# Will this change to a Trainium2 kernel pass its check?

The kernel runs 3 model parts in a row (fnetb, mingru, cerebras) on the 8 cores of one Trainium2 chip. It is written with Tile and Bass and kept as a source tree under src/, which a build step joins into one file. The check builds it, runs it in the instruction-level simulator with the race detector on, and compares the outputs with a reference. The source before the change passes.

## The change

~~~diff
--- a/src/common/exchange.py
+++ b/src/common/exchange.py
@@ -9,8 +9,12 @@
 class Exchange:
     def __init__(self, env):
         self.env = env
+        self.turn = 0
     @contextmanager
     def open(self, dst, stream=None):
+        if stream is None:
+            self.turn += 1
+            stream = f"turn_{self.turn % 2}"
         with self.env.tc.collective(replica_groups=GROUP, alternate_barrier_sems=True, shared_outs=[dst], sems=1,
                                     stream=stream) as cc:
             yield Port(self.env, cc, dst)
--- a/src/common/stream.py
+++ b/src/common/stream.py
@@ -1,6 +1,6 @@
 from src.common.env import P
 from src.common.ordering import wait_for
-FIRST_DEPTH, DEPTH = 8, 3
+FIRST_DEPTH, DEPTH = 8, 6
 class Stream:
     def __init__(self, env):
         self.env = env
--- a/src/mingru/recurrence.py
+++ b/src/mingru/recurrence.py
@@ -39,14 +39,19 @@
         ps = project(env, w_y, c, slice(0, 2), c % 4)
         env.nc.scalar.activation(side[:, c], ps[:], ACT.Silu)
     env.put(side=side)
+def weigh_scans(env):
+    nc = env.nc
+    side, local, prefix = env.get("side", "local", "prefix")
+    for c in range(INNER_BLOCKS):
+        nc.vector.tensor_tensor(prefix[:, c], prefix[:, c], side[:, c], ALU.mult)
+        engine = nc.gpsimd if c % 2 else nc.vector
+        engine.tensor_tensor(local[:, c], local[:, c], side[:, c], ALU.mult)
 def finish_scans(env):
-    nc = env.nc
-    local, prefix, start, side = env.get("local", "prefix", "start", "side")
+    local, prefix, start = env.get("local", "prefix", "start")
     trail = env.arena.take("mingru.trail")
     for slot in (OTHER, OWN):
         for c in range(INNER_BLOCKS):
-            state = local[:, c, slot, :]
-            nc.vector.scalar_tensor_tensor(state, prefix[:, c, slot, :], start[:, slot, c : c + 1], state, ALU.mult, ALU.add)
-            nc.gpsimd.tensor_tensor(trail[:, c, slot, :], state, side[:, c, slot, :], ALU.mult)
+            env.nc.vector.scalar_tensor_tensor(trail[:, c, slot, :], prefix[:, c, slot, :], start[:, slot, c : c + 1],
+                                               local[:, c, slot, :], ALU.mult, ALU.add)
     env.put(trail=trail)
 
--- a/src/schedule.py
+++ b/src/schedule.py
@@ -20,7 +20,7 @@
 from src.mingru import norms as mingru_norms
 from src.mingru.chain import share_ends, start_states
 from src.mingru.out_proj import out_proj
-from src.mingru.recurrence import finish_scans, local_scans, side_branch
+from src.mingru.recurrence import finish_scans, local_scans, side_branch, weigh_scans
 def keys_in(first, last):
     return lambda env: load_keys(env, range(first, last))
 def keys_turned(first, engines):
@@ -39,30 +39,36 @@
     ("f.mix_time", mix_time),
     ("f.columns", widen_columns),
     ("f.mix_width", mix_width),
+    ("c.load", keys_in(0, 4)),
     ("f.norm_a", norm_a),
     ("f.rows", fnetb_loads.spread_rows),
     ("f.up", fnetb_block.up),
     ("f.down", fnetb_block.down),
+    ("c.keys", keys_turned(0, "aaaaaa")),
     ("f.norm_b", norm_b),
     ("hold", hold("f.sums")),
-    ("c.load", keys_in(0, 4)),
     ("m.load", mingru_loads.load_side_and_out),
+    ("c.load", keys_in(4, 7)),
+    ("m.load", mingru_loads.load_gate_up),
+    ("m.load", mingru_loads.load_down),
     ("m.norm_a", mingru_norms.norm_a),
-    ("m.load", mingru_loads.load_gate_up),
     ("m.place", lambda env: env.consts.spread_place(7)),
     ("m.scans", local_scans),
     ("m.share_ends", share_ends),
     ("m.side", side_branch),
-    ("c.keys", keys_turned(0, "aaaa")),
+    ("m.weigh", weigh_scans),
+    ("c.keys", keys_turned(6, "aaaa")),
     ("m.start", start_states),
     ("m.finish", finish_scans),
+    ("c.load", keys_in(7, 8)),
     ("m.out", out_proj),
-    ("c.keys", keys_turned(4, "aaaa")),
     ("hold", hold("m.sums")),
-    ("m.load", mingru_loads.load_down),
-    ("c.load", keys_in(4, 7)),
     ("c.load", cerebras_loads.load_qkv),
+    ("c.load", values_in(0)),
+    ("c.keys", keys_turned(10, "aaaaa")),
     ("m.norm_m", mingru_norms.norm_m),
+    ("c.load", keys_in(8, 10)),
+    ("c.load", values_in(1)),
     ("f.store", lambda env: store_tokens(env, 0, env.get("y0")[:])),
     ("m.gate_up", mingru_block.gate_up),
     ("c.clear", clear_spread),
@@ -70,18 +76,14 @@
     ("c.bias", cerebras_loads.spread_bias_down),
     ("m.down", mingru_block.down),
     ("c.clear", cerebras_norms.clear_slots),
-    ("c.keys", keys_turned(8, "adadad")),
+    ("c.hand_over", hand_over),
+    ("c.keys", keys_turned(15, "adada")),
     ("hold", hold("y1")),
-    ("c.load", keys_in(7, 10)),
-    ("c.load", values_in(0)),
-    ("c.hand_over", hand_over),
-    ("c.keys", keys_turned(14, "adadad")),
     ("c.load", keys_in(10, 12)),
-    ("c.keys", keys_turned(20, "adad")),
-    ("c.load", values_in(1)),
+    ("c.load", cerebras_loads.load_up),
+    ("c.load", cerebras_loads.load_out),
+    ("c.keys", keys_turned(20, "dada")),
     ("c.load", values_in(2)),
-    ("c.load", cerebras_loads.load_out),
-    ("c.load", cerebras_loads.load_up),
     ("c.norm_a", cerebras_norms.norm_a),
     ("c.query", query),
     ("c.query", spread_query),
~~~

## Review

The diff raises DEPTH from 3 to 6 in src/common/stream.py, adds a turn-based stream name in src/common/exchange.py, and moves key loads earlier. This grep asks where DEPTH, Exchange streams, the trail, local, prefix and side tiles, and the arena placements are set.

~~~text
$ grep -rnE 'DEPTH|stream|mingru\.(trail|side|local|prefix)|"(trail|side|local|prefix)"|\.open\(|def hold|def take|def load_keys|def keys_turned' src
src/main.py:8:from src.common.stream import Stream
src/main.py:21:        env.stream = Stream(env)
src/schedule.py:26:def keys_turned(first, engines):
src/schedule.py:30:def hold(mark):
src/schedule.py:31:    return lambda env: env.stream.hold(mark)
src/schedule.py:34:    ("short", lambda env: env.stream.shorten()),
src/common/halves.py:9:    with env.exchange.open(theirs[:]) as port:
src/common/outputs.py:6:    with env.exchange.open(box[:, :, :], "store") as port:
src/common/outputs.py:12:    with env.exchange.open(box[:], "store") as port:
src/common/arena.py:28:    def take(self, name, copy=0, parts=P):
src/common/arena.py:34:    def take_all(self, name):
src/common/stream.py:3:FIRST_DEPTH, DEPTH = 8, 3
src/common/stream.py:7:        self.ring = [env.tc.alloc_semaphore(f"stream_{i}") for i in range(FIRST_DEPTH)]
src/common/stream.py:9:        self.depth = FIRST_DEPTH
src/common/stream.py:12:        self.depth = DEPTH
src/common/stream.py:13:    def hold(self, mark):
src/common/stream.py:23:            wait_for(self.env, section, self.holder, "the stream is held")
src/common/env.py:13:        self.arena = self.consts = self.exchange = self.stream = None
src/common/exchange.py:13:    def open(self, dst, stream=None):
src/common/exchange.py:15:                                    stream=stream) as cc:
src/fnetb/norm_a.py:8:    with env.exchange.open(x1[:, OTHER, :]) as port:
src/fnetb/loads.py:4:    take, ins, stream = env.arena.take, env.ins, env.stream
src/fnetb/loads.py:6:    stream.load(time, [(time[:, i, :], ins[name][:, :]) for i, name in enumerate(("fnetb_cos_t", "fnetb_sin_t"))])
src/fnetb/loads.py:9:        stream.load(tile, [(tile[:], rows[:, 2 * i : 2 * i + 2, :])])
src/fnetb/loads.py:12:        stream.load(tile, [(tile[:, j], rows[j][:, 2 * i : 2 * i + 2, :]) for j in range(2)])
src/fnetb/loads.py:16:    env.stream.rows(w_up, "fnetb_w_m0up", 1)
src/fnetb/loads.py:20:    env.stream.rows(w_down, "fnetb_w_m0down", 3)
src/mingru/chain.py:9:    local, prefix = env.get("local", "prefix")
src/mingru/chain.py:12:    with env.exchange.open(all_ends[:]) as port:
src/mingru/plan.py:14:    "prefix": ("val", 12288, SCAN, F32),
src/mingru/plan.py:15:    "side": ("val", 18432, SCAN, BF16),
src/mingru/plan.py:16:    "trail": ("val", 21504, SCAN, BF16),
src/mingru/recurrence.py:14:    keep, feed, prefix = take("mingru.keep"), take("mingru.feed"), take("mingru.prefix")
src/mingru/recurrence.py:37:    side, w_y = env.arena.take("mingru.side"), env.get("mingru_w_y")
src/mingru/recurrence.py:44:    local, prefix, start, side = env.get("local", "prefix", "start", "side")
src/mingru/recurrence.py:45:    trail = env.arena.take("mingru.trail")
src/mingru/out_proj.py:5:    y0, trail, w_o = env.get("y0", "trail", "mingru_w_o")
src/mingru/loads.py:3:    env.stream.rows(tile, f"mingru_{source}", step)
src/mingru/norms.py:7:    with env.exchange.open(h[:, OTHER, :]) as port:
src/cerebras/mix.py:23:    with env.exchange.open(every[:]) as port:
(50 lines in all)
~~~

The grep showed the ring of FIRST_DEPTH semaphores at src/common/stream.py:7, the depth at lines 9 and 12, the hold at 13 and its wait at 23, and placements in src/mingru/plan.py. This read asks how depth indexes the ring.

~~~text
$ cat -n src/common/stream.py | sed -n '1,50p'
1	from src.common.env import P
2	from src.common.ordering import wait_for
3	FIRST_DEPTH, DEPTH = 8, 3
4	class Stream:
5	    def __init__(self, env):
6	        self.env = env
7	        self.ring = [env.tc.alloc_semaphore(f"stream_{i}") for i in range(FIRST_DEPTH)]
8	        self.turn = 0
9	        self.depth = FIRST_DEPTH
10	        self.holder = None
11	    def shorten(self):
12	        self.depth = DEPTH
13	    def hold(self, mark):
14	        self.holder = self.env.marks[mark]
15	    def load(self, tile, pieces):
16	        tc, sem = self.env.tc, self.ring[self.turn % self.depth]
17	        self.turn += 1
18	        with tc.tile_critical(done={(sem, 16 * len(pieces)): [tile[:]]}):
19	            section = tc.active_crit_inst
20	            for out, in_ in pieces:
21	                self.env.nc.sync.dma_start(out=out, in_=in_).then_inc(sem, 16)
22	        if self.holder is not None:
23	            wait_for(self.env, section, self.holder, "the stream is held")
24	            self.holder = None
25	    def rows(self, tile, name, step, source=None):
26	        source = self.env.ins[name] if source is None else source
27	        rows = source.rearrange("(p k) n -> p k n", p=P)
28	        for k in range(0, tile.shape[1], step):
29	            self.load(tile, [(tile[:, k : k + step, :], rows[:, k : k + step, :])])
~~~

src/common/stream.py:16-24 showed that a load takes ring semaphore turn modulo depth, issues on the sync queue, and that a hold adds a wait to one load only. src/schedule.py is in the diff; this read asks where loads stood relative to holds before the change, and what follows.

~~~text
$ cat -n src/schedule.py | sed -n '19,98p'
19	from src.mingru import loads as mingru_loads
20	from src.mingru import norms as mingru_norms
21	from src.mingru.chain import share_ends, start_states
22	from src.mingru.out_proj import out_proj
23	from src.mingru.recurrence import finish_scans, local_scans, side_branch
24	def keys_in(first, last):
25	    return lambda env: load_keys(env, range(first, last))
26	def keys_turned(first, engines):
27	    return lambda env: turn_keys(env, range(first, first + len(engines)), engines)
28	def values_in(chunk):
29	    return lambda env: load_values(env, chunk)
30	def hold(mark):
31	    return lambda env: env.stream.hold(mark)
32	STAGES = (
33	    ("f.load", fnetb_loads.load_transform),
34	    ("short", lambda env: env.stream.shorten()),
35	    ("f.load", fnetb_loads.load_up),
36	    ("f.load", fnetb_loads.load_down),
37	    ("m.load", mingru_loads.load_gates),
38	    ("f.turn", turn_time),
39	    ("f.mix_time", mix_time),
40	    ("f.columns", widen_columns),
41	    ("f.mix_width", mix_width),
42	    ("f.norm_a", norm_a),
43	    ("f.rows", fnetb_loads.spread_rows),
44	    ("f.up", fnetb_block.up),
45	    ("f.down", fnetb_block.down),
46	    ("f.norm_b", norm_b),
47	    ("hold", hold("f.sums")),
48	    ("c.load", keys_in(0, 4)),
49	    ("m.load", mingru_loads.load_side_and_out),
50	    ("m.norm_a", mingru_norms.norm_a),
51	    ("m.load", mingru_loads.load_gate_up),
52	    ("m.place", lambda env: env.consts.spread_place(7)),
53	    ("m.scans", local_scans),
54	    ("m.share_ends", share_ends),
55	    ("m.side", side_branch),
56	    ("c.keys", keys_turned(0, "aaaa")),
57	    ("m.start", start_states),
58	    ("m.finish", finish_scans),
59	    ("m.out", out_proj),
60	    ("c.keys", keys_turned(4, "aaaa")),
61	    ("hold", hold("m.sums")),
62	    ("m.load", mingru_loads.load_down),
63	    ("c.load", keys_in(4, 7)),
64	    ("c.load", cerebras_loads.load_qkv),
65	    ("m.norm_m", mingru_norms.norm_m),
66	    ("f.store", lambda env: store_tokens(env, 0, env.get("y0")[:])),
67	    ("m.gate_up", mingru_block.gate_up),
68	    ("c.clear", clear_spread),
69	    ("c.bias", cerebras_loads.pick_biases),
70	    ("c.bias", cerebras_loads.spread_bias_down),
71	    ("m.down", mingru_block.down),
72	    ("c.clear", cerebras_norms.clear_slots),
73	    ("c.keys", keys_turned(8, "adadad")),
74	    ("hold", hold("y1")),
75	    ("c.load", keys_in(7, 10)),
76	    ("c.load", values_in(0)),
77	    ("c.hand_over", hand_over),
78	    ("c.keys", keys_turned(14, "adadad")),
79	    ("c.load", keys_in(10, 12)),
80	    ("c.keys", keys_turned(20, "adad")),
81	    ("c.load", values_in(1)),
82	    ("c.load", values_in(2)),
83	    ("c.load", cerebras_loads.load_out),
84	    ("c.load", cerebras_loads.load_up),
85	    ("c.norm_a", cerebras_norms.norm_a),
86	    ("c.query", query),
87	    ("c.query", spread_query),
88	    ("c.scores", scores),
89	    ("c.key", key),
90	    ("c.new", new_scores),
91	    ("c.value", value),
92	    ("c.load", cerebras_loads.load_down),
93	    ("c.softmax", softmax),
94	    ("c.weights", spread_weights),
95	    ("c.mix", mix),
96	    ("c.out", cerebras_out),
97	    ("m.store", lambda env: store_tokens(env, 1, env.get("y1")[:])),
98	    ("c.norm_m", cerebras_norms.norm_m),
~~~

The first grep pointed to src/mingru/plan.py:14-16 with tile offsets inside the region named val. This grep asks what offset, shape and region each planned tile has across the plan files, for the keys, values, loads and mingru scans.

~~~text
$ grep -rnE '"[a-z_0-9.]+": ?\(|^[A-Z_]+ ?(,|=)|^PLAN|REGION' src
src/main.py:14:PLANS = {"const": CONST_PLAN, "fnetb": FNETB_PLAN, "mingru": MINGRU_PLAN, "cerebras": CEREBRAS_PLAN}
src/schedule.py:32:STAGES = (
src/common/halves.py:2:CHUNK = 384
src/common/halves.py:3:WIDTH = 2 * CHUNK
src/common/halves.py:4:OWN, OTHER = 0, 1
src/common/arena.py:4:ZONES = {
src/common/arena.py:5:    "const": (0, 8192),
src/common/arena.py:6:    "key": (8192, 49152),
src/common/arena.py:7:    "val": (57344, 49152),
src/common/arena.py:8:    "wa": (106496, 36864),
src/common/arena.py:9:    "wb": (143360, 36864),
src/common/arena.py:10:    "act": (180224, 30720),
src/common/arena.py:12:BANK_BYTES = 2048
src/common/arena.py:13:BANKS = 8
src/common/arena.py:14:SIZE = {BF16: 2, F32: 4}
src/common/stream.py:3:FIRST_DEPTH, DEPTH = 8, 3
src/common/consts.py:6:BEFORE, NOT_BEFORE, ODD, EVEN = 0, 3, 6, 7
src/common/consts.py:7:PLAN = {
src/common/consts.py:8:    "ident": ("const", 0, [P], BF16),
src/common/consts.py:9:    "ident32": ("const", 256, [P], F32),
src/common/consts.py:10:    "ones": ("const", 768, [P], BF16),
src/common/consts.py:11:    "place_row": ("const", 1024, [9], F32),
src/common/consts.py:12:    "columns": ("const", 1088, [count(COLUMNS)], F32),
src/common/consts.py:13:    "rows": ("const", 1536, [sum(n for _, n in ROWS)], BF16),
src/common/consts.py:14:    "minus_half": ("const", 7520, [1], F32),
src/common/consts.py:15:    "place_short": ("const", 7552, [9], BF16),
src/common/consts.py:16:    "place": ("const", 7584, [9], F32),
src/common/consts.py:17:    "short_columns": ("act", 0, [count(COLUMNS)], BF16),
src/common/consts.py:18:    "heads": ("act", 29440, [P], BF16),
src/common/consts.py:19:    "early_rows": ("act", 12288, [sum(n for _, n in EARLY_ROWS)], BF16),
src/common/vectors.py:3:COLUMNS = (
src/common/vectors.py:9:ROWS = (
src/common/vectors.py:12:HEADS = ("cerebras_b_q", "cerebras_b_k")
src/common/vectors.py:13:EARLY_ROWS = (("fnetb_g_b0", 768), ("fnetb_b_b0", 768))
src/common/env.py:5:ALU = mybir.AluOpType
src/common/env.py:6:ACT = mybir.ActivationFunctionType
src/common/env.py:7:CORES = 8
src/common/env.py:8:P = 128
src/common/exchange.py:5:GROUP = [list(range(CORES))]
src/common/exchange.py:6:ARMS = 128
(207 lines in all)
~~~

The grep showed the zones at src/common/arena.py:4-10 but cut off before the family plans; the schedule read showed the old loads held by f.sums, m.sums and y1. This grep asks for the offset and shape of each tile that lies in a zone.

~~~text
$ grep -rnE '\("(key|val|wa|wb|act)", |^[A-Z_]+(, [A-Z_]+)* = .*\[' src
src/common/consts.py:17:    "short_columns": ("act", 0, [count(COLUMNS)], BF16),
src/common/consts.py:18:    "heads": ("act", 29440, [P], BF16),
src/common/consts.py:19:    "early_rows": ("act", 12288, [sum(n for _, n in EARLY_ROWS)], BF16),
src/common/exchange.py:5:GROUP = [list(range(CORES))]
src/fnetb/plan.py:4:    "x": ("key", 0, [2, WIDTH], BF16, 4),
src/fnetb/plan.py:5:    "width": ("key", 12288, [2, 2, WIDTH], BF16, 3),
src/fnetb/plan.py:6:    "time": ("key", 30720, [2, TOKENS], BF16),
src/fnetb/plan.py:7:    "turned_time": ("key", 34816, [TIME_BLOCKS, 256], BF16),
src/fnetb/plan.py:8:    "x_own": ("key", 38912, [WIDTH], BF16),
src/fnetb/plan.py:9:    "mixed": ("key", 40448, [BLOCKS, 256], BF16),
src/fnetb/plan.py:10:    "w_up": ("val", 0, [BLOCKS, HALF_HIDDEN], BF16),
src/fnetb/plan.py:11:    "w_down": ("val", 18432, [HIDDEN_BLOCKS, WIDTH], BF16),
src/fnetb/plan.py:12:    "normed": ("act", 0, [WIDTH], BF16),
src/fnetb/plan.py:13:    "x1": ("act", 3072, [2, WIDTH], BF16),
src/fnetb/plan.py:14:    "hidden": ("act", 6144, [HIDDEN_BLOCKS, 2, 128], BF16),
src/fnetb/plan.py:15:    "mine": ("act", 12288, [WIDTH], BF16),
src/fnetb/plan.py:16:    "theirs": ("act", 15360, [WIDTH], BF16),
src/fnetb/plan.py:17:    "sum": ("act", 18432, [WIDTH], F32),
src/fnetb/plan.py:18:    "gain": ("act", 24576, [WIDTH], BF16),
src/fnetb/plan.py:19:    "bias": ("act", 26112, [WIDTH], BF16),
src/fnetb/plan.py:20:    "y": ("act", 27648, [WIDTH], BF16),
src/mingru/plan.py:3:SCAN = [INNER_BLOCKS, 2, 128]
src/mingru/plan.py:5:    "w_f": ("wa", 0, [BLOCKS, HALF_INNER], BF16),
src/mingru/plan.py:6:    "w_u": ("wa", 9216, [BLOCKS, HALF_INNER], BF16),
src/mingru/plan.py:7:    "w_y": ("wa", 18432, [BLOCKS, HALF_INNER], BF16),
src/mingru/plan.py:8:    "w_o": ("wa", 27648, [INNER_BLOCKS, WIDTH], BF16),
src/mingru/plan.py:9:    "w_gate": ("wb", 0, [BLOCKS, HALF_HIDDEN], BF16),
src/mingru/plan.py:10:    "w_up": ("wb", 12288, [BLOCKS, HALF_HIDDEN], BF16),
src/mingru/plan.py:11:    "w_down": ("wb", 24576, [HIDDEN_BLOCKS, WIDTH], BF16),
src/mingru/plan.py:12:    "keep": ("val", 0, SCAN, F32),
src/mingru/plan.py:13:    "feed": ("val", 6144, SCAN, F32),
src/mingru/plan.py:14:    "prefix": ("val", 12288, SCAN, F32),
src/mingru/plan.py:15:    "side": ("val", 18432, SCAN, BF16),
src/mingru/plan.py:16:    "trail": ("val", 21504, SCAN, BF16),
src/mingru/plan.py:22:    "normed": ("act", 0, [WIDTH], BF16),
src/mingru/plan.py:23:    "h": ("act", 3072, [2, WIDTH], BF16),
src/mingru/plan.py:24:    "mine": ("act", 12288, [WIDTH], BF16),
src/mingru/plan.py:25:    "theirs": ("act", 15360, [WIDTH], BF16),
src/mingru/plan.py:26:    "sum": ("act", 18432, [WIDTH], F32),
src/mingru/plan.py:27:    "normed_m": ("act", 1536, [WIDTH], BF16),
(80 lines in all)
~~~

The result gave the fnetb zones, key 0 to 40448 among them, and the mingru scan tiles in val, but was cut off before cerebras. src/common/arena.py:28 holds take; this read asks how tiles that share bytes in a zone are ordered against each other.

~~~text
$ cat -n src/common/arena.py | sed -n '1,60p'
1	from math import prod
2	from concourse import bass
3	from src.common.env import BF16, F32, P
4	ZONES = {
5	    "const": (0, 8192),
6	    "key": (8192, 49152),
7	    "val": (57344, 49152),
8	    "wa": (106496, 36864),
9	    "wb": (143360, 36864),
10	    "act": (180224, 30720),
11	}
12	BANK_BYTES = 2048
13	BANKS = 8
14	SIZE = {BF16: 2, F32: 4}
15	class Arena:
16	    def __init__(self, tc, stack, plans):
17	        self.sbuf = stack.enter_context(tc.tile_pool(name="arena", bufs=1))
18	        self.psum = stack.enter_context(tc.tile_pool(name="banks", bufs=1, space=bass.MemoryType.PSUM))
19	        self.small_pool = stack.enter_context(tc.tile_pool(name="small", bufs=2))
20	        self.plan = {f"{layer}.{name}": spec for layer, plan in plans.items() for name, spec in plan.items()}
21	        for name, (zone, at, shape, dtype, *copies) in self.plan.items():
22	            need = prod(shape) * SIZE[dtype] * (copies[0] if copies else 1)
23	            assert at % 32 == 0 and at + need <= ZONES[zone][1], f"{name} does not fit in zone {zone}: {at} + {need}"
24	        self.serial = 0
25	    def label(self, name):
26	        self.serial += 1
27	        return f"{name.replace('.', '_')}_{self.serial}"
28	    def take(self, name, copy=0, parts=P):
29	        zone, at, shape, dtype, *copies = self.plan[name]
30	        assert copy < (copies[0] if copies else 1)
31	        offset = ZONES[zone][0] + at + copy * prod(shape) * SIZE[dtype]
32	        label = self.label(name)
33	        return self.sbuf.tile([parts, *shape], dtype, name=label, tag=label, offset=offset)
34	    def take_all(self, name):
35	        return [self.take(name, i) for i in range(self.plan[name][4])]
36	    def bank(self, name, bank, shape=(512,), dtype=F32, parts=P):
37	        assert prod(shape) * SIZE[dtype] <= (BANKS - bank) * BANK_BYTES
38	        label = self.label(f"ps_{name}")
39	        return self.psum.tile([parts, *shape], dtype, name=label, tag=label, offset=bank * BANK_BYTES)
40	    def small(self, tag, shape, dtype=F32, parts=P):
41	        return self.small_pool.tile([parts, *shape], dtype, name=tag, tag=tag)
~~~

src/common/arena.py:28-33 placed each tile at its zone offset with a fresh tag. Those lines did not show how sharers are ordered. The diff moves keys and values loads; this grep asks where the cerebras loads and turns are defined and which tiles they place.

~~~text
$ grep -rnE '\("(key|val|wa|wb|act)", |take\(|arena\.bank\(|def |stream\.|bank\(' src/cerebras
src/cerebras/mix.py:6:def weighted_sum(env, head, bank):
src/cerebras/mix.py:9:    ps = env.arena.bank("mix", bank, [P])
src/cerebras/mix.py:18:def mix(env):
src/cerebras/mix.py:21:    out, turned, every = take("cerebras.mix"), take("cerebras.mix_turned"), take("cerebras.all_mix")
src/cerebras/spread.py:4:def spread_query_view(tile, head):
src/cerebras/spread.py:8:def left(tile, head, group, slot):
src/cerebras/spread.py:11:def spread_weight_view(tile, head, s):
src/cerebras/spread.py:16:def weight_left(tile, head, group, quad, j):
src/cerebras/hand_over.py:1:def hand_over(env):
src/cerebras/hand_over.py:2:    x, y1 = env.arena.take("cerebras.x"), env.get("y1")
src/cerebras/plan.py:4:    "keys_full": ("key", 0, [128, 128], BF16),
src/cerebras/plan.py:5:    "keys_shared": ("key", 32768, [64, 128], BF16),
src/cerebras/plan.py:6:    "raw_key": ("key", 32768, [16, 128], BF16, 4),
src/cerebras/plan.py:7:    "raw_val": ("val", 36864, [16, 128], BF16, 3),
src/cerebras/plan.py:8:    "values": ("val", 0, [16, 4, 128], BF16, 3),
src/cerebras/plan.py:9:    "w_q": ("wa", 0, [BLOCKS, 256], BF16),
src/cerebras/plan.py:10:    "w_k": ("wa", 6144, [BLOCKS, 256], BF16),
src/cerebras/plan.py:11:    "w_v": ("wa", 12288, [BLOCKS, 256], BF16),
src/cerebras/plan.py:12:    "w_up": ("wa", 18432, [BLOCKS, CORE_HIDDEN], BF16),
src/cerebras/plan.py:13:    "w_down": ("wa", 0, [HIDDEN_BLOCKS, WIDTH], BF16),
src/cerebras/plan.py:14:    "spread_q": ("wb", 0, [6144], BF16),
src/cerebras/plan.py:15:    "spread_p": ("wb", 12288, [6144], BF16),
src/cerebras/plan.py:16:    "w_o": ("wb", 24576, [BLOCKS, COLS], BF16),
src/cerebras/plan.py:19:    "x": ("act", 0, [HALF_WIDTH], BF16),
src/cerebras/plan.py:20:    "normed": ("act", 21504, [WIDTH], BF16),
src/cerebras/plan.py:21:    "q": ("act", 3072, [2, 128], BF16),
src/cerebras/plan.py:22:    "k": ("act", 3584, [2, 128], BF16),
src/cerebras/plan.py:23:    "v": ("act", 4096, [2, 128], F32),
src/cerebras/plan.py:24:    "scratch": ("act", 5120, [128], F32),
src/cerebras/plan.py:25:    "h": ("act", 6144, [2, BLOCKS, 128], BF16),
src/cerebras/plan.py:26:    "weights": ("act", 12288, [2, 4, 4, 32], BF16),
src/cerebras/plan.py:27:    "mix": ("act", 14336, [2, 128], BF16),
src/cerebras/plan.py:28:    "mix_turned": ("act", 14848, [COLS], BF16),
src/cerebras/plan.py:29:    "all_mix": ("act", 15360, [8, COLS], BF16),
src/cerebras/plan.py:30:    "x2": ("act", 18432, [COLS], F32),
src/cerebras/plan.py:31:    "x2_short": ("act", 19200, [COLS], BF16),
src/cerebras/plan.py:32:    "all_x2": ("act", 19584, [8, COLS], BF16),
src/cerebras/plan.py:33:    "normed_m": ("act", 22656, [WIDTH], BF16),
src/cerebras/plan.py:34:    "h_m": ("act", 6144, [BLOCKS, 128], BF16),
src/cerebras/plan.py:35:    "hidden": ("act", 9216, [HIDDEN_BLOCKS, 128], BF16),
(106 lines in all)
~~~

The result placed raw_key at key 32768 with four copies, which at src/cerebras/plan.py:5-6 covers keys_shared and, by src/fnetb/plan.py:6-9, x_own and mixed. Open are the bytes of x_own, the reuse of raw_key and the banks of turn_keys. This grep asks who takes and reads each.

~~~text
$ grep -rnE 'def (load|turn)_(keys|values)|raw_key|raw_val|keys_full|keys_shared|marks\[|def mark|x_own|"mixed"|arena\.bank\(|PSUM_BANK|banks?=|bank_of|(fnetb|cerebras)\.(x|values)"' src
src/common/halves.py:11:            ps = env.arena.bank("other", 2 + c)
src/common/halves.py:20:        ps = env.arena.bank("own", 4 + c)[:, :CHUNK]
src/common/stream.py:14:        self.holder = self.env.marks[mark]
src/common/consts.py:60:        self.x_own = env.arena.take("fnetb.x_own")
src/common/consts.py:63:        with env.tc.tile_critical(done={(sem, 32): [self.place_row[:], self.x_own[:]]}):
src/common/consts.py:64:            env.nc.scalar.dma_start(out=self.x_own[:], in_=env.ins["fnetb_x"][bass.ds(number * P, P), :]).then_inc(sem, 16)
src/common/consts.py:70:        ps = arena.bank("place", bank, [9])
src/common/vectors.py:43:    turned = env.arena.bank("heads", bank, [2, 3], dtype=BF16)
src/common/vectors.py:51:        ps = env.arena.bank("spread_row", bank, [step])
src/common/turns.py:5:    turned = env.arena.bank(name, bank, [len(blocks), rows], BF16)
src/fnetb/plan.py:8:    "x_own": ("key", 38912, [WIDTH], BF16),
src/fnetb/plan.py:9:    "mixed": ("key", 40448, [BLOCKS, 256], BF16),
src/fnetb/block.py:10:        ps = env.arena.bank("up", i % 4, [slots.stop - slots.start, P])
src/fnetb/loads.py:5:    time, x, width = take("fnetb.time"), env.arena.take_all("fnetb.x"), env.arena.take_all("fnetb.width")
src/fnetb/loads.py:13:    env.put(time=time, x=x, width=width, x_own=env.consts.x_own)
src/fnetb/transform.py:15:    sums = [env.arena.bank("mix", 2 + j, [2, 256]) for j in range(3)]
src/fnetb/transform.py:26:    x_own, mixed, width = env.get("x_own", "mixed", "width")
src/fnetb/transform.py:27:    outs = [env.arena.bank("width", 5 + c) for c in range(2)]
src/fnetb/transform.py:35:        env.nc.tensor.matmul(outs[c][:, :CHUNK], env.consts.ident[:], x_own[:, cols[c]], start=False, stop=True)
src/mingru/block.py:12:            ps.append(env.arena.bank("gate_up", bank, [slots.stop - slots.start, P]))
src/mingru/recurrence.py:8:    ps = env.arena.bank("project", bank, [slots.stop - slots.start, P])
src/cerebras/mix.py:9:    ps = env.arena.bank("mix", bank, [P])
src/cerebras/hand_over.py:2:    x, y1 = env.arena.take("cerebras.x"), env.get("y1")
src/cerebras/plan.py:4:    "keys_full": ("key", 0, [128, 128], BF16),
src/cerebras/plan.py:5:    "keys_shared": ("key", 32768, [64, 128], BF16),
src/cerebras/plan.py:6:    "raw_key": ("key", 32768, [16, 128], BF16, 4),
src/cerebras/plan.py:7:    "raw_val": ("val", 36864, [16, 128], BF16, 3),
src/cerebras/block.py:8:        ps = env.arena.bank("up", 2 + f % 2, [P])
src/cerebras/block.py:19:            ps = env.arena.bank("down", 4 + c)
src/cerebras/block.py:23:    ps = env.arena.bank("sum", 0, [COLS])
src/cerebras/cache.py:7:RAW = [("raw_key", i) for i in range(4)] + [("raw_val", i % 3) for i in range(8)]
src/cerebras/cache.py:13:def load_values(env, chunk):
src/cerebras/cache.py:14:    tile = env.arena.take("cerebras.values", chunk)
src/cerebras/cache.py:21:def load_keys(env, chunks):
src/cerebras/cache.py:25:        env.live.setdefault("raw_keys", {})[chunk] = tile
src/cerebras/cache.py:34:def turn_keys(env, groups, engines):
src/cerebras/cache.py:35:    keys, raw = env.live.setdefault("keys", {}), env.get("raw_keys")
src/cerebras/cache.py:40:            keys[head] = env.arena.take(("cerebras.keys_full", "cerebras.keys_shared")[head])
src/cerebras/scores.py:17:        ps = env.arena.bank("scores", 2 + head, [P])
src/cerebras/scores.py:30:        ps = env.arena.bank("new", 6 + head, [P])
(44 lines in all)
~~~

The result showed src/fnetb/transform.py:35 reading x_own inside the width mix, and src/cerebras/cache.py:7 putting later raw keys in raw_val slots; turn order is still to be read there. The diff alternates collective streams; this grep asks how a stream name chooses barrier semaphores and orders collectives.

~~~text
$ grep -rnE 'alternate_barrier_sems|barrier_sems?\b|collective_stream|streams?\[|stream: ?(str|Optional)|\.stream\b|stream is None' lib/concourse
(library or docs, not printed)
~~~

The grep pointed to lib/concourse/tile.py:619 and 1857-1911, where the stream name is part of a barrier set's key; how collectives of two streams are ordered was not shown. This read asks what the contract around line 619 requires of successive collectives and of shared destinations.

~~~text
$ cat -n lib/concourse/tile.py | sed -n '600,679p'
(library or docs, not printed)
~~~

Around line 619 lib/concourse/tile.py said that collectives of different streams, on the same groups, have separate barrier semaphores and separate tokens, that they are ordered against each other only through a ring slot or kept semaphore that both take and through shared DMA queues, and that data readiness has to be declared with wait_inc. This read asks which slots, sources and destinations Port declares in src/common/exchange.py.

~~~text
$ cat -n src/common/exchange.py | sed -n '1,60p'
1	from contextlib import contextmanager
2	from concourse import mybir
3	from concourse.replica_groups import get_cc_xor_peer_info
4	from src.common.env import ALU, CORES
5	GROUP = [list(range(CORES))]
6	ARMS = 128
7	def engines_to(distance):
8	    return 16 if distance < 4 else 8
9	class Exchange:
10	    def __init__(self, env):
11	        self.env = env
12	    @contextmanager
13	    def open(self, dst, stream=None):
14	        with self.env.tc.collective(replica_groups=GROUP, alternate_barrier_sems=True, shared_outs=[dst], sems=1,
15	                                    stream=stream) as cc:
16	            yield Port(self.env, cc, dst)
17	class Port:
18	    def __init__(self, env, cc, dst):
19	        self.env, self.cc, self.dst = env, cc, dst
20	        (self.arrived,) = cc.sems
21	    def arms(self, *engines):
22	        for arm in self.env.tc.SwitchCoreId([mybir.EngineType.Pool, *engines], n=ARMS):
23	            yield arm, arm.logical % CORES
24	    def send(self, arm, distance, dst, src):
25	        peer = get_cc_xor_peer_info(arm.logical, distance)
26	        self.cc.remote_dma(dst, src, remote_sem=self.arrived, pid=peer.peer_pid, routing_id=peer.peer_routing_id,
27	                           dma_engine_mask=peer.peer_dma_mask)
28	    def receive(self, total):
29	        self.cc.wait_inc(self.arrived, total, acquire=[self.dst])
30	    def swap(self, src):
31	        for arm, _ in self.arms():
32	            self.send(arm, 1, self.dst, src)
33	        self.receive(16)
34	    def to_same_parity(self, src):
35	        for arm, rank in self.arms():
36	            for distance in (2, 4, 6):
37	                self.send(arm, distance, self.dst[:, rank // 2, :], src)
38	        self.receive(sum(map(engines_to, (2, 4, 6))))
39	    def to_first(self, src, store_own, store_rest):
40	        for arm, rank in self.arms(mybir.EngineType.SP):
41	            if rank:
42	                self.send(arm, rank, self.dst[:, rank, :], src)
43	            else:
44	                self.cc.wait_entry_barrier(synchronizes=[self.dst])
45	                store_own()
46	                self.receive(sum(engines_to(r) for r in range(1, CORES)))
47	                store_rest()
48	    def from_first(self, src, keep_own):
49	        for arm, rank in self.arms():
50	            if rank:
51	                self.cc.wait_entry_barrier(synchronizes=[self.dst])
52	                self.receive(engines_to(rank))
53	            else:
54	                for distance in (4, 5, 6, 7, 2, 3, 1):
55	                    self.send(arm, distance, self.dst, src)
56	                keep_own()
57	    def all_gather(self, src):
58	        self.receive(self.cc.remote_dma_broadcast_einops(self.dst, src, remote_sem=self.arrived, repeat="R p f -> S p R f"))
59	    def all_to_all(self, src):
60	        total = self.cc.remote_dma_broadcast_einops(self.dst, src, remote_sem=self.arrived, rearrange="R p (S f) -> S p R f")
~~~

src/common/exchange.py:18-31 showed one arrival slot per collective, remote sends without local_sem, and arrivals acquiring the destination. src/cerebras/cache.py:7 puts chunks 4 to 11 in three raw_val slots; this read asks which groups read each chunk, which banks they use and when keys_shared is taken.

~~~text
$ cat -n src/cerebras/cache.py | sed -n '1,60p'
1	from concourse import bass
2	from src.common.env import ACT, P
3	from src.common.turns import turn_blocks
4	QUADS = 16
5	FULL = 2
6	KEY_CHUNKS = (8, 4)
7	RAW = [("raw_key", i) for i in range(4)] + [("raw_val", i % 3) for i in range(8)]
8	def one_head(env, source, shared):
9	    parity = env.consts.parity(env.nc.sync)
10	    if shared:
11	        return source[bass.ds(parity * 64, 64), 1:2, :, :].rearrange("n o t e -> (n o) t e")
12	    return source[:, bass.ds(parity * 2, 1), :, :].rearrange("n o t e -> (n o) t e")
13	def load_values(env, chunk):
14	    tile = env.arena.take("cerebras.values", chunk)
15	    env.live.setdefault("values", {})[chunk] = tile
16	    shared, n = chunk >= FULL, 4 * QUADS
17	    head = one_head(env, env.ins["cerebras_v_past"], shared)
18	    rows = head[(0 if shared else n * chunk) :][:n].rearrange("(g s) (i j) e -> s i g (j e)", s=4, j=4)
19	    for s in range(4):
20	        env.stream.load(tile, [(tile[s * 32 : (s + 1) * 32].rearrange("p g j e -> p g (j e)"), rows[s])])
21	def load_keys(env, chunks):
22	    for chunk in chunks:
23	        name, slot = RAW[chunk]
24	        tile = env.arena.take(f"cerebras.{name}", slot)
25	        env.live.setdefault("raw_keys", {})[chunk] = tile
26	        shared = chunk >= KEY_CHUNKS[0]
27	        head = one_head(env, env.ins["cerebras_k_past"], shared)
28	        if shared:
29	            first = 16 * (chunk - KEY_CHUNKS[0])
30	            pieces = [(tile[h * 64 : (h + 1) * 64], head[:, h * 64 + first : h * 64 + first + 16, :]) for h in range(2)]
31	        else:
32	            pieces = [(tile[:], head[:, 16 * chunk : 16 * (chunk + 1), :])]
33	        env.stream.load(tile, pieces)
34	def turn_keys(env, groups, engines):
35	    keys, raw = env.live.setdefault("keys", {}), env.get("raw_keys")
36	    for group, engine in zip(groups, engines, strict=True):
37	        chunk, half = divmod(group, 2)
38	        head = int(chunk >= KEY_CHUNKS[0])
39	        if head not in keys:
40	            keys[head] = env.arena.take(("cerebras.keys_full", "cerebras.keys_shared")[head])
41	        turned = turn_blocks(env, 6 + group % 2, [raw[chunk][:, 8 * half + t, :] for t in range(8)], "keys")
42	        first = 8 * (group - 2 * KEY_CHUNKS[0] * head)
43	        if head:
44	            out = keys[1][:].rearrange("p n (h t) -> p h n t", h=2)[:, :, :, first : first + 8]
45	            source = turned[:].rearrange("p t (h n) -> p h n t", h=2)
46	        else:
47	            out, source = keys[0][:, :, first : first + 8], turned[:].rearrange("p t n -> p n t")
48	        env.nc.vector.tensor_copy(out, source) if engine == "d" else env.nc.scalar.activation(out, source, ACT.Copy)
~~~

src/cerebras/cache.py:34-48 showed two groups per chunk, banks 6 and 7, and keys_shared taken from chunk 8 on, so the raw_val reuse order can be worked out. Left open: how waits on shared ring semaphores are derived, the body of start_states, and src/mingru/plan.py:17-21. What does the check report?

## Verdict

1. The change moves key and value loads earlier, deepens the load ring, alternates collective streams and multiplies side into local and prefix before the start states are applied.
2. Key zone: raw_key (key 32768 to 49152) covers x_own and mixed. src/fnetb/transform.py:26-35 reads x_own and fetches mixed in the width mix, which likely precedes the new load. keys_full is first taken after f.down.
3. raw_val slots: chunk 7 reuses chunk 4's slot after groups 8 and 9; chunks 8 and 9 follow groups up to 14, which finish chunks 5 and 6; chunks 10 and 11 follow groups up to 19, which finish chunks 7 and 8. keys_shared starts at group 16, after chunks 0 to 3 are turned. values(2) follows group 23.
4. Banks: turns use 6 and 7 (src/cerebras/cache.py:41); halves uses from 2 and from 4, so sums held for norm_b are likely apart.
5. Val zone: values(0) and values(1) come after finish_scans and out_proj; raw_val begins at 36864, above trail's end at 24576.
6. Streams weigh most: separate tokens give no mutual order beyond that of common ring slots, kept semaphores and DMA queues, but each stream has its own barrier sets, a ready signal waits, among other things, until its own ring slots have reached every arrival declared on them before it, in whatever stream (except those it settled), and receive acquires dst.
7. The algebra is unchanged; src/mingru/chain.py:9-12 fetches local and prefix beside the all_ends exchange. start_states and ring waits stay open, likely safe.

Forecast: passes.

## The check

~~~text
tile_stack_fnetb_mingru_cerebras.py: 42 modules, 1349 lines
Relative error of output 0 in the simulator: 3.581e-03
Relative error of output 1 in the simulator: 6.006e-03
Relative error of output 2 in the simulator: 7.166e-03
1 passed
~~~

## What the pass rests on

The check passed with output errors from 3.581e-03 to 7.166e-03, so the ring waits left open came out safe. Chunks 4 and 7 share a raw_val slot. This grep asks how Tile treats a tile read after another tile takes its bytes.

~~~text
$ grep -rnE 'potentially conflicting|waiting for tile slot|overlap[a-z]* (tile|tensor|slot|alloc)|(tile|slot)s? (that|which) overlap|offset: ?(int|Optional)|[Ii]mplicit(ly)? release|released? (when|once|after|before)' lib/concourse
(library or docs, not printed)
~~~

The grep did not show how Tile treats a read after another tile takes its bytes; it pointed to lib/concourse/tile_rust.pyi:128, where an offset argument is declared for a tile. This read asks what that stub promises for tiles at overlapping offsets.

~~~text
$ cat -n lib/concourse/tile_rust.pyi | sed -n '95,174p'
(library or docs, not printed)
~~~

This grep asks what the pages in docs say about tiles at a fixed offset whose bytes overlap, and about the wait for a tile slot.

~~~text
$ grep -rnE 'overlap.*tile|tile.*overlap|tile slot|offset=|releas(e|ed|es) .*tile|tile.* releas' docs
(library or docs, not printed)
~~~

The stub at line 128 only declares the offset argument; the search of docs pointed to docs/trainium-docs/programming-models/02-tile.md:48-69, where overlapping tiles are allowed and a first write waits for earlier tiles. This read asks what a tile's first write waits for when an earlier tile has its bytes.

~~~text
$ cat -n docs/trainium-docs/programming-models/02-tile.md | sed -n '46,68p'
(library or docs, not printed)
~~~

The Tile page showed that overlapping offsets are allowed and that a tile's first write waits for the last use of tiles written earlier on its bytes. src/cerebras/cache.py:7 keeps chunks 8 to 11 off keys_shared. This patch asks whether that slot choice keeps the early load of chunk 9 free of a cycle.

The slot table at src/cerebras/cache.py:7 keeps chunk 9 in raw_val while group 16 first writes keys_shared. With chunk 9 in raw_key slot 0, at key 32768 inside keys_shared, and loaded before group 16, the first write of keys_shared has to wait for groups 18 and 19 to be turned. Group 18 uses bank 6 and has to wait for group 16's copy out of that bank, which is that first write. The two waits should close a cycle, which Tile's scheduler should report as a deadlock at the build.

~~~diff
--- a/src/cerebras/cache.py
+++ b/src/cerebras/cache.py
@@ -4,7 +4,7 @@
 QUADS = 16
 FULL = 2
 KEY_CHUNKS = (8, 4)
-RAW = [("raw_key", i) for i in range(4)] + [("raw_val", i % 3) for i in range(8)]
+RAW = [("raw_key", i) for i in range(4)] + [("raw_key", 0) if i == 5 else ("raw_val", i % 3) for i in range(8)]
 def one_head(env, source, shared):
     parity = env.consts.parity(env.nc.sync)
     if shared:
~~~

Deadlock at the build: Tile's scheduler likely refuses the kernel, with group 16's copy into keys_shared waiting for chunk 9's last turn, and group 18's turn waiting for bank 6.

~~~text
tile_stack_fnetb_mingru_cerebras.py: 42 modules, 1349 lines
E   concourse.bass_interp.DeadlockException: Deadlock detected!
E   Tile ps_keys_207_3435 (needed by I-3436, InstMatmult from src/common/turns.py:7) is waiting for a slot of tag 'ps_keys_207' (without tag= or offset=, a tile's tag is its name) of pool 'banks' (bufs=1); live tiles on the bytes of that tag's free slots: ps_keys_205_3415.
E   Tile cerebras_keys_shared_204_3414 (needed by I-3434, InstActivation from src/cerebras/cache.py:48) is waiting for a slot of tag 'cerebras_keys_shared_204' (without tag= or offset=, a tile's tag is its name) of pool 'arena' (bufs=1); live tiles on the bytes of that tag's free slots: cerebras_raw_key_162_2461.
E   Tile cerebras_values_217_3535 (needed by I-5064, InstRemoteWaitInc from src/common/stream.py:18) is waiting for a slot of tag 'cerebras_values_217' (without tag= or offset=, a tile's tag is its name) of pool 'arena' (bufs=1); live tiles on the bytes of that tag's free slots: cerebras_raw_val_209_3457, cerebras_raw_val_210_3463.
E   If tiles on the same bytes must be live at the same time, give one of them other bytes, for example with offset= or a larger ring window.
Core 0 deadlocked waiting for tile slot ps_keys_207_3435 (space=PSUM, bytes=262144, tag=Some("ps_keys_207_banks_98")) in I-3436
Core 0 deadlocked waiting for tile slot cerebras_keys_shared_204_3414 (space=SB, bytes=2097152, tag=Some("cerebras_keys_shared_204_arena_95")) in I-3434
Core 0 deadlocked waiting for tile slot cerebras_values_217_3535 (space=SB, bytes=2097152, tag=Some("cerebras_values_217_arena_95")) in I-5064
Core 0 deadlocked waiting for tile slot cerebras_keys_shared_204_3414 (space=SB, bytes=2097152, tag=Some("cerebras_keys_shared_204_arena_95")) in I-3424
(cores stuck: [0]; every core's waits and its program are in check.log)
1 failed
~~~

## Why

RAW in src/cerebras/cache.py, which the diff leaves alone, puts key chunks 8 to 11 in raw_val, off the bytes of keys_shared, so the first copy into keys_shared, for group 16, has no tile of chunk 9 to wait out. With chunk 9 moved to raw_key slot 0, inside keys_shared, the build deadlocked: keys_shared waited for a live raw_key tile, and a later ps_keys tile for a live ps_keys tile, likely group 18 behind group 16 on bank 6. The runs do not isolate the alternating streams, the depth of 6, weigh_scans or the moved loads.

In these runs, with chunk 9 loaded before group 16's copy into keys_shared, the kernel passed where chunk 9 lay outside keys_shared and deadlocked at the build where it lay inside.

Read before the verdict: src/common/stream.py:1-50, src/schedule.py:19-98, src/common/arena.py:1-60, lib/concourse/tile.py:600-679, src/common/exchange.py:1-60, src/cerebras/cache.py:1-60.
